# Will this change to a Trainium2 kernel pass its check?

The kernel runs 3 model parts in a row (ast, sdxl, stablelm) on the 8 cores of one Trainium2 chip. It is written with Tile and Bass and kept as a source tree under src/, which a build step joins into one file. The check builds it, runs it in the instruction-level simulator with the race detector on, and compares the outputs with a reference. The source before the change passes.

## The change

~~~diff
--- a/src/common/arena.py
+++ b/src/common/arena.py
@@ -76,6 +76,7 @@
     lm_mixT=(45440, 1536),
     lm_y=(46976, 2048),
     lm_mix_all=(49920, 6144),
+    lm_tail=(57600, 2048),
     lm_raw_k=(57600, 1536),
     lm_raw_q=(59136, 1536),
     lm_vT=(60672, 1536),
--- a/src/stablelm/attention.py
+++ b/src/stablelm/attention.py
@@ -5,7 +5,8 @@
 CHUNKS = ((0, 0), (LOCAL, PART), (288, 0), (480, 0))
 def score(k, p, h, t):
     nc, bank = k.nc, k.arena.banks[(0, 1, 5)[(2 * h + t) % 3]]
-    k.dve.wait(nc.tensor, p.sums[PAIRS + h // 2])
+    for tally, mark in p.sums[h // 2] + p.sums[PAIRS + h // 2]:
+        tally.wait(nc.tensor, mark)
     bank.claim(nc.tensor)
     q, near = p.Q[:, h, t * PART : (t + 1) * PART], (t + 1) * PART
     nc.tensor.matmul(bank.ap[:PART, :near], lhsT=q, rhs=p.K[:, h, :near], start=True, stop=False)
--- a/src/stablelm/heads.py
+++ b/src/stablelm/heads.py
@@ -63,17 +63,21 @@
     ins = nc.tensor.matmul(spun.ap[:, :LOCAL], lhsT=p.tables[:, :P], rhs=raw, start=True, stop=True)
     k.pe.wait(nc.vector, k.pe.tick(ins))
     if len(p.sums) >= 2:
-        k.dve.wait(nc.gpsimd, p.sums[-2])
+        for tally, mark in p.sums[-2]:
+            for eng in (nc.gpsimd, nc.vector):
+                tally.wait(eng, mark)
+    k.pool.wait(nc.gpsimd, k.pool.at)
     m = k.pool.tick(nc.gpsimd.tensor_tensor(turned[:], raw, p.cos[:], op=ALU.mult))
     s = p.spun[n % 2]
-    k.dve.wait(nc.vector, k.dve.tick(nc.vector.tensor_tensor(s[:], spun.ap[:, :LOCAL], p.sin[:], op=ALU.mult)))
+    spun_mark = k.dve.tick(nc.vector.tensor_tensor(s[:], spun.ap[:, :LOCAL], p.sin[:], op=ALU.mult))
     spun.give(k.dve)
-    k.pool.wait(nc.vector, m)
-    out = p.K if name == "k" else p.Q
-    for side in range(2):
+    out, marks = p.K if name == "k" else p.Q, []
+    for side, (eng, tally) in enumerate(((nc.vector, k.dve), (nc.gpsimd, k.pool))):
         rows = slice(side * HEAD, (side + 1) * HEAD)
-        k.dve.tick(nc.vector.tensor_tensor(out[:HEAD, 2 * b + side, :], turned[rows], s[rows], op=ALU.add))
-    p.sums.append(k.dve.at)
+        k.pool.wait(eng, m)
+        k.dve.wait(eng, spun_mark)
+        marks.append((tally, tally.tick(eng.tensor_tensor(out[:HEAD, 2 * b + side, :], turned[rows], s[rows], op=ALU.add))))
+    p.sums.append(marks)
 def turn_values(k, p, mark):
     nc, banks = k.nc, k.arena.banks
     k.act.wait(nc.tensor, mark)
@@ -89,7 +93,7 @@
         bank.give(tally)
 def far(k, p, name, src, dst):
     pool, ex = k.nc.gpsimd, k.exchange
-    for tally in (k.dve, k.act):
+    for tally in (k.dve, k.act, k.pool):
         tally.wait(pool, tally.at)
     flat = lambda t: t.rearrange("p h n -> p (h n)") if len(t.shape) == 3 else t.rearrange("p c h e -> p (c h e)")
     ex.send(name, lambda me, to: [(flat(src), flat(dst))] if me < DIE else [], distances=(DIE,))
--- a/src/stablelm/output.py
+++ b/src/stablelm/output.py
@@ -7,19 +7,32 @@
     k.exchange.send(f"lm_mix{b}", lambda me, to: [(p.mixT[:, b, :], p.mix_all[:, me % DIE, b, :])], distances=range(DIE))
     p.got["lm_mix", b] = k.exchange.got(f"lm_mix{b}")
 def project(k, p):
-    nc = k.nc
+    nc, (wide, narrow) = k.nc, k.arena.banks[0:2]
     tally, mark = p.got["lm_x"]
-    tally.wait(nc.vector, mark)
-    for t, ((first, n), bank) in enumerate(zip(ROWS, k.arena.banks[0:2])):
+    for eng in (nc.vector, nc.tensor):
+        tally.wait(eng, mark)
+    last = (PAIRS - 1, DIE - 1)
+    for t, ((first, n), bank) in enumerate(zip(ROWS, (wide, narrow))):
         bank.claim(nc.tensor)
+        if t == 1:
+            nc.tensor.matmul(bank.ap[:n, :OWN_COLS], lhsT=k.ident[:n, :n], rhs=p.xres[:n, t, :], start=True, stop=False)
         for b in range(PAIRS):
             tally, mark = p.got["lm_mix", b]
             tally.wait(nc.tensor, mark)
             for i in range(DIE):
-                lhsT, w = p.mix_all[:, i, b, first : first + n], chunk(k, "o", PAIRS * i + b)
-                ins = nc.tensor.matmul(bank.ap[:n, :OWN_COLS], lhsT=lhsT, rhs=w, start=(b, i) == (0, 0), stop=(b, i) == (PAIRS - 1, DIE - 1))
-        k.pe.wait(nc.vector, k.pe.tick(ins))
-        m = k.dve.tick(nc.vector.tensor_tensor(p.y[:n, t, :], bank.ap[:n, :OWN_COLS], p.xres[:n, t, :], op=ALU.add))
+                lhsT, w, tile = p.mix_all[:, i, b, first : first + n], chunk(k, "o", PAIRS * i + b), t * (i % 2)
+                start = (b, i) in (((0, 0),) if t == 0 else ((0, 1),))
+                stop = (b, i) in ((last,) if t == 0 else (last, (PAIRS - 1, DIE - 2)))
+                ins = nc.tensor.matmul(bank.ap[tile * n : (tile + 1) * n, :OWN_COLS], lhsT=lhsT, rhs=w, start=start, stop=stop)
+        m = k.pe.tick(ins)
+        if t == 0:
+            k.pe.wait(nc.vector, m)
+            other = p.xres[:n, t, :]
+        else:
+            k.pe.wait(nc.scalar, m)
+            k.act.wait(nc.vector, k.act.tick(nc.scalar.copy(p.tail[:n], bank.ap[n : 2 * n, :OWN_COLS])))
+            other = p.tail[:n]
+        m = k.dve.tick(nc.vector.tensor_tensor(p.y[:n, t, :], bank.ap[:n, :OWN_COLS], other, op=ALU.add))
         bank.give(k.dve)
         k.dve.wait(nc.gpsimd, m)
         send_rows(k, p, t, n)
--- a/src/stablelm/plan.py
+++ b/src/stablelm/plan.py
@@ -48,6 +48,7 @@
         self.mixT = a.shared("lm_mixT", [P, PAIRS, LOCAL], BF16)
         self.x_odd = a.shared("lm_x_odd", [OWN, Y_WIDTH], BF16)
         self.y = a.shared("lm_y", [P, 2, OWN_COLS], BF16)
+        self.tail = a.shared("lm_tail", [HEAD, OWN_COLS], F32)
         self.nmb, self.recs = a.kept("nmb", [P, HEADS, 2], BF16, tag="lm_nmb"), sdxl.maxima[2]
         self.rows = [k.nc.dram_tensor(f"y2_{t}", [n, WIDTH], BF16) for t, (_, n) in enumerate(OUT)]
         scratch = SHARED + SHARED_PLAN["scratch"][0] + 1024
~~~

## Review

Nothing has been printed yet beyond the change itself, which places lm_tail at 57600, splits the rotary sums over two engines and packs the narrow projection into two row halves of a bank. Which tensors does src/common/arena.py place near bytes 57600 to 59648?

~~~text
$ cat -n src/common/arena.py | sed -n '1,80p'
1	from src.common.dims import BANK, BF16, F32, P
2	from src.common.tally import Slot
3	RING = 91 * 1024
4	KEPT = RING
5	KEPT_PLAN = dict(
6	    ident=(0, 256),
7	    cols=(256, 1024),
8	    wide=(1280, 9216),
9	    x=(10496, 5120),
10	    xb=(15616, 5120),
11	    xn=(20736, 2560),
12	    hT=(23296, 1920),
13	    mix_in=(25216, 1920),
14	    stats=(27136, 192),
15	    small=(27328, 64),
16	    nm2=(27392, 64),
17	    nmb=(27456, 64),
18	    recs=(27520, 64),
19	    onehot=(27584, 1024),
20	    nmc=(28608, 64),
21	    nmcT=(28672, 1152),
22	    kvc=(29824, 832),
23	    lm_tables=(30656, 512),
24	    lm_cos=(31168, 384),
25	    lm_sin=(31840, 384),
26	    lm_masks=(32512, 512),
27	    idle=(33024, 1024),
28	    lm_shift=(34048, 32),
29	    token=(34112, 64),
30	)
31	KEPT_BYTES = 34176
32	SHARED = KEPT + KEPT_BYTES
33	SHARED_PLAN = dict(
34	    Q=(0, 3840),
35	    K=(3840, 7680),
36	    V=(11520, 3968),
37	    PT0=(15488, 4608),
38	    PT1=(20096, 4608),
39	    mixT=(24704, 2304),
40	    mixn0=(27008, 384),
41	    mixn1=(27392, 384),
42	    ast_hT=(49920, 4608),
43	    sdxl_hTq=(54528, 7680),
44	    scratch=(30336, 2304),
45	    KTc=(33280, 2560),
46	    Vs=(27776, 2560),
47	    Vc=(35840, 3840),
48	    mem=(57600, 4096),
49	    memT=(62208, 4096),
50	    q2=(7680, 3840),
51	    PTc=(39680, 3840),
52	    mix_tok=(27904, 2560),
53	    hT_all=(49920, 7680),
54	    sdxl_part=(21760, 7680),
55	    ast_hid=(39680, 4608),
56	    ast_part=(44288, 4608),
57	    ast_sums=(62208, 4608),
58	    sums_in=(39680, 10240),
59	    hid=(57600, 7680),
60	    act0=(65280, 768),
61	    act1=(66048, 768),
62	    lm_hT=(0, 3840),
63	    lm_xres=(3840, 2048),
64	    lm_K=(5888, 3072),
65	    lm_V=(8960, 2112),
66	    lm_K_far=(11520, 3072),
67	    lm_V_far=(14592, 2112),
68	    lm_Q=(16704, 3072),
69	    lm_wv=(29440, 10240),
70	    lm_t0=(39680, 768),
71	    lm_t1=(40448, 768),
72	    lm_spun0=(41216, 768),
73	    lm_spun1=(41984, 768),
74	    lm_PT0=(42752, 1344),
75	    lm_PT1=(44096, 1344),
76	    lm_mixT=(45440, 1536),
77	    lm_y=(46976, 2048),
78	    lm_mix_all=(49920, 6144),
79	    lm_raw_k=(57600, 1536),
80	    lm_raw_q=(59136, 1536),
~~~

The plan places lm_raw_k at 57600 for 1536 bytes and lm_raw_q at 59136 for 1536, so lm_tail at 57600 for 2048 would overlie both, besides mem, hid and sdxl_hTq. What does the unchanged rotary code in src/stablelm/heads.py read and write in lm_raw_k and lm_raw_q, and on which engines?

~~~text
$ cat -n src/stablelm/heads.py | sed -n '1,80p'
1	from src.common.chip import ARMS, rank_of
2	from src.common.dims import ACTF, ALU, BF16, DIE, HEAD, P
3	from src.common.exchange import ENGINES
4	from src.stablelm.config import LOCAL, PAIRS, PART, XN_CHUNKS
5	from src.stablelm.weights import NAMES, scaled
6	def bias_of(p, name, b):
7	    n = PAIRS * NAMES.index(name) + b
8	    return p.bias[:, n : n + 1]
9	def project(k, p, name, bank, b):
10	    nc = k.nc
11	    bank.claim(nc.tensor)
12	    for tally, mark in p.scaled[name]:
13	        tally.wait(nc.tensor, mark)
14	    out = bank.ap[:, :LOCAL].rearrange("p (r n) -> p r n", r=DIE)
15	    for c in range(XN_CHUNKS):
16	        w = scaled(k, p, name, c)
17	        ins = nc.tensor.matmul(out, lhsT=w[:, b * P : (b + 1) * P], rhs=p.hT_all[:, :, c, :], start=c == 0, stop=c == XN_CHUNKS - 1)
18	    m = k.pe.tick(ins)
19	    if b == PAIRS - 1:
20	        for i in range(2):
21	            k.stream.release(f"lm_{name}{i}", m)
22	    return m
23	def qkv(k, p):
24	    nc, banks = k.nc, k.arena.banks
25	    k.dve.wait(nc.scalar, p.bias_mark)
26	    for tally, mark in (p.h_own, p.got["lm_h"]):
27	        tally.wait(nc.tensor, mark)
28	    lag = None
29	    for b in range(PAIRS):
30	        m = evacuate(k, p, "k", b, banks[b % 2])
31	        if lag:
32	            rotate(k, p, *lag)
33	        lag = (b, "k", b, m)
34	    for b in range(PAIRS):
35	        bank = banks[4 + b % 2]
36	        k.pe.wait(nc.scalar, project(k, p, "v", bank, b))
37	        k.act.tick(nc.scalar.copy(p.vT[:, b, :], bank.ap[:, :LOCAL]))
38	        bank.give(k.act)
39	        if lag:
40	            rotate(k, p, *lag)
41	            lag = None
42	            far(k, p, "lm_K", p.K[0:HEAD], p.K_far[0:HEAD])
43	    v_mark = k.act.at
44	    for b in range(PAIRS):
45	        m = evacuate(k, p, "q", b, banks[b % 2])
46	        if b == 0:
47	            turn_values(k, p, v_mark)
48	            far(k, p, "lm_V", p.V[:PART], p.V_far[:PART])
49	        if lag:
50	            rotate(k, p, *lag)
51	        lag = (b, "q", b, m)
52	    p.lag = lag
53	def evacuate(k, p, name, b, bank):
54	    k.pe.wait(k.nc.scalar, project(k, p, name, bank, b))
55	    m = k.act.tick(k.nc.scalar.activation(p.raw[name][:, b, :], bank.ap[:, :LOCAL], ACTF.Identity, bias=bias_of(p, name, b)))
56	    bank.give(k.act)
57	    return m
58	def rotate(k, p, n, name, b, ready):
59	    nc, spun, turned, raw = k.nc, k.arena.banks[2 + n % 2], p.turned[n % 2], p.raw[name][:, b, :]
60	    k.act.wait(nc.tensor, ready)
61	    k.act.wait(nc.gpsimd, ready)
62	    spun.claim(nc.tensor)
63	    ins = nc.tensor.matmul(spun.ap[:, :LOCAL], lhsT=p.tables[:, :P], rhs=raw, start=True, stop=True)
64	    k.pe.wait(nc.vector, k.pe.tick(ins))
65	    if len(p.sums) >= 2:
66	        k.dve.wait(nc.gpsimd, p.sums[-2])
67	    m = k.pool.tick(nc.gpsimd.tensor_tensor(turned[:], raw, p.cos[:], op=ALU.mult))
68	    s = p.spun[n % 2]
69	    k.dve.wait(nc.vector, k.dve.tick(nc.vector.tensor_tensor(s[:], spun.ap[:, :LOCAL], p.sin[:], op=ALU.mult)))
70	    spun.give(k.dve)
71	    k.pool.wait(nc.vector, m)
72	    out = p.K if name == "k" else p.Q
73	    for side in range(2):
74	        rows = slice(side * HEAD, (side + 1) * HEAD)
75	        k.dve.tick(nc.vector.tensor_tensor(out[:HEAD, 2 * b + side, :], turned[rows], s[rows], op=ALU.add))
76	    p.sums.append(k.dve.at)
77	def turn_values(k, p, mark):
78	    nc, banks = k.nc, k.arena.banks
79	    k.act.wait(nc.tensor, mark)
80	    for c, (eng, tally) in enumerate(((nc.vector, k.dve), (nc.scalar, k.act))):
~~~

Lines 58 to 76 of src/stablelm/heads.py show the rotary chain before the change, with raw, turned and spun tiles; it writes K and Q from DVE at line 75. The change waits on p.sums entries as lists of tally and mark pairs in score. What does src/stablelm/attention.py read and wait for, and which banks does it use and hand back?

~~~text
$ cat -n src/stablelm/attention.py | sed -n '1,75p'
1	from src.common.dims import ACTF, ALU, AXIS, BF16, HEAD, P, SCALE
2	from src.stablelm.config import HEADS, LOCAL, PAIRS, PART
3	from src.stablelm.heads import rotate
4	from src.stablelm.output import share_mix
5	CHUNKS = ((0, 0), (LOCAL, PART), (288, 0), (480, 0))
6	def score(k, p, h, t):
7	    nc, bank = k.nc, k.arena.banks[(0, 1, 5)[(2 * h + t) % 3]]
8	    k.dve.wait(nc.tensor, p.sums[PAIRS + h // 2])
9	    bank.claim(nc.tensor)
10	    q, near = p.Q[:, h, t * PART : (t + 1) * PART], (t + 1) * PART
11	    nc.tensor.matmul(bank.ap[:PART, :near], lhsT=q, rhs=p.K[:, h, :near], start=True, stop=False)
12	    nc.tensor.matmul(bank.ap[:PART, near - PART : near], lhsT=k.ident[:, :PART], rhs=p.masks[:, 0, :PART], start=False, stop=True)
13	    tally, mark = p.got["lm_K"]
14	    tally.wait(nc.tensor, mark)
15	    ins = nc.tensor.matmul(bank.ap[:PART, near : near + LOCAL], lhsT=q, rhs=p.K_far[:, h, :], start=True, stop=True)
16	    k.pe.wait(nc.vector, k.pe.tick(ins))
17	    k.dve.tick(nc.vector.tensor_reduce(p.nmb[:PART, h, t : t + 1], bank.ap[:PART, : near + LOCAL], axis=AXIS.X, op=ALU.max, negate=True))
18	    bank.give(k.dve)
19	    p.maxima[h] = k.dve.at
20	def row(k, p, h):
21	    nc = k.nc
22	    bank = k.arena.banks[7]
23	    k.dve.wait(nc.tensor, p.maxima[h])
24	    bank.claim(nc.tensor)
25	    out = bank.ap[HEAD : HEAD + 1]
26	    for t in range(2):
27	        ins = nc.tensor.matmul(out[:, t * PART : (t + 1) * PART], lhsT=p.nmb[:PART, h, t : t + 1], rhs=k.ident[:PART, :PART], start=True, stop=True)
28	    k.pe.wait(nc.scalar, k.pe.tick(ins))
29	    p.rows_done[h] = k.act.tick(nc.scalar.copy(p.Q[HEAD : HEAD + 1, h, :], out[:, :LOCAL]))
30	    bank.give(k.act)
31	def probs(k, p, h):
32	    nc, pt = k.nc, p.PT[h % 2]
33	    k.act.wait(nc.tensor, p.rows_done[h])
34	    q, ident, mask = p.Q[:, h, :], k.ident[:, :PART], p.masks[:, 1, :PART]
35	    near, far = k.arena.banks[2 + h % 2], k.arena.banks[4]
36	    near.claim(nc.tensor)
37	    nc.tensor.matmul(near.ap[:PART, :LOCAL], lhsT=p.K[:, h, :PART], rhs=q, start=True, stop=False)
38	    nc.tensor.matmul(near.ap[:PART, :PART], lhsT=ident, rhs=mask, start=False, stop=True)
39	    last = near.ap[:PART, LOCAL : LOCAL + PART]
40	    nc.tensor.matmul(last, lhsT=p.K[:, h, PART:], rhs=q[:, PART:], start=True, stop=False)
41	    ins = nc.tensor.matmul(last, lhsT=ident, rhs=mask, start=False, stop=True)
42	    k.pe.wait(nc.scalar, k.pe.tick(ins))
43	    pt.claim(nc.scalar)
44	    n = LOCAL + PART
45	    k.act.tick(nc.scalar.activation(pt.ap[:PART, :n], near.ap[:PART, :n], ACTF.Exp, scale=SCALE))
46	    near.give(k.act)
47	    far.claim(nc.tensor)
48	    for c in range(2):
49	        ins = nc.tensor.matmul(far.ap[:PART, c * LOCAL : (c + 1) * LOCAL], lhsT=p.K_far[:, h, c * PART : (c + 1) * PART], rhs=q, start=True, stop=True)
50	    k.pe.wait(nc.scalar, k.pe.tick(ins))
51	    p.probs_done[h] = k.act.tick(nc.scalar.activation(pt.ap[:PART, n : n + 2 * LOCAL], far.ap[:PART, : 2 * LOCAL], ACTF.Exp, scale=SCALE))
52	    far.give(k.act)
53	def values(k, p, h):
54	    nc, width = k.nc, HEAD + 1
55	    k.act.wait(nc.tensor, p.probs_done[h])
56	    bank, pt = k.arena.banks[6], p.PT[h % 2]
57	    bank.claim(nc.tensor)
58	    if h == 0:
59	        tally, mark = p.got["lm_V"]
60	        tally.wait(nc.tensor, mark)
61	    for t in range(2):
62	        out = bank.ap[:PART, (2 * (h % 2) + t) * width : (2 * (h % 2) + t + 1) * width]
63	        chunks = [n for n in range(4) if n != 1 or t == 1]
64	        for n in chunks:
65	            col = CHUNKS[n][0] + t * PART - CHUNKS[n][1]
66	            v = (p.V, p.V_far)[n // 2][:, n % 2, h, :width]
67	            ins = nc.tensor.matmul(out, lhsT=pt.ap[:, col : col + PART], rhs=v, start=n == 0, stop=n == chunks[-1])
68	    m = k.pe.tick(ins)
69	    pt.give(k.pe)
70	    if h % 2 == 0:
71	        return
72	    k.pe.wait(nc.vector, m)
73	    b = h // 2
74	    src = bank.ap[:PART, : 4 * width].rearrange("t (h q e) -> t h q e", h=2, q=2)
75	    rec = p.recs[:PART, b % 2, :].rearrange("t (h q) -> t h q", h=2)
~~~

The arena's banks are Slot objects imported from src/common/tally.py at line 2 of src/common/arena.py. How are wait, tick, at, claim and give defined there?

~~~text
$ grep -rnE . src/common/tally.py
1:class Tally:
2:    def __init__(self, tc, name):
3:        self.sem = tc.alloc_semaphore(name)
4:        self.at = 0
5:        self.seen = {}
6:    def tick(self, ins, by=1):
7:        ins.then_inc(self.sem, by)
8:        self.at += by
9:        return self.at
10:    def expect(self, by):
11:        self.at += by
12:        return self.at
13:    def wait(self, eng, mark):
14:        if mark > self.seen.get(eng.engine, 0):
15:            eng.wait_ge(self.sem, mark)
16:            self.seen[eng.engine] = mark
17:class Slot:
18:    def __init__(self, ap):
19:        self.ap = ap
20:        self.credits = []
21:    def claim(self, eng):
22:        for tally, mark in self.credits:
23:            tally.wait(eng, mark)
24:        self.credits = []
25:    def give(self, tally, mark=None):
26:        self.credits.append((tally, tally.at if mark is None else mark))
~~~

src/common/tally.py lines 6 to 16 show a wait as a plain count with a per-engine skip, so a tally is safe where its increments come in order. Hazards opened: pool-tally increments, turned and spun reuse, K and Q readers, the tail bytes, the bank halves, PE completion order, lm_x waiters. The numbers that fix the row halves and the parity of rotations are not shown yet. What values do PAIRS, PART, LOCAL, ROWS and OWN_COLS have in src/stablelm/config.py?

~~~text
$ grep -rnE = src/stablelm/config.py
1:WIDTH = 2048
2:CHUNKS = 16
3:XN_CHUNKS = 10
4:POSITIONS = 320
5:OWN = 48
6:LOCAL = 192
7:PART = 96
8:OWN_COLS = 512
9:HEADS = 8
10:PAIRS = HEADS // 2
11:ROTARY = 8
12:EPS = 1e-6
13:ROWS = ((0, 128), (128, 64))
14:OUT = ((0, 128), (128, 64), (192, 128))
15:Y_WIDTH = 1280
16:NEVER = -(2.0**100)
~~~

The narrow projection now interleaves two accumulation groups in one bank, rows split in halves. Which pages speak of the start flag, the zero region, or accumulation groups of PSUM?

~~~text
$ grep -rnE 'zero.region|accumulat\w+ group|pending.zero|start=True|start_flag|accumulation flag' docs
(library or docs, not printed)
~~~

What do the values, mix and driver loops in the rest of src/stablelm/attention.py wait on after the scores?

~~~text
$ cat -n src/stablelm/attention.py | sed -n '72,135p'
72	    k.pe.wait(nc.vector, m)
73	    b = h // 2
74	    src = bank.ap[:PART, : 4 * width].rearrange("t (h q e) -> t h q e", h=2, q=2)
75	    rec = p.recs[:PART, b % 2, :].rearrange("t (h q) -> t h q", h=2)
76	    k.dve.wait(nc.vector, k.dve.tick(nc.vector.reciprocal(rec, src[:, :, :, HEAD])))
77	    for side in range(2):
78	        wide = rec[:, side, :].unsqueeze(2).to_broadcast([PART, 2, HEAD])
79	        k.dve.tick(nc.vector.tensor_tensor(p.mix[:PART, :, 2 * b + side, :], src[:, side, :, :HEAD], wide, op=ALU.mult))
80	    bank.give(k.dve)
81	    p.divided[b] = k.dve.at
82	def turn(k, p, b):
83	    nc, last = k.nc, b == PAIRS - 1
84	    k.dve.wait(nc.tensor, p.divided[b])
85	    bank = k.arena.banks[6]
86	    bank.claim(nc.tensor)
87	    out = bank.ap.bitcast(BF16)[:, 2 * 4 * (HEAD + 1) :]
88	    for t in range(2):
89	        src = p.mix[:PART, t, 2 * b : 2 * b + 2, :].rearrange("t h e -> t (h e)")
90	        ins = nc.tensor.transpose(out[:, t * PART : (t + 1) * PART], src, k.ident[:PART, :PART])
91	    m = k.pe.tick(ins)
92	    n = 2 * PAIRS + b
93	    bias, dst = p.bias[:, n : n + 1], p.mixT[:, b, :]
94	    if last:
95	        k.pe.wait(nc.vector, m)
96	        k.dve.tick(nc.vector.tensor_scalar(dst, out[:, :LOCAL], bias, None, ALU.add))
97	        bank.give(k.dve)
98	    else:
99	        k.pe.wait(nc.scalar, m)
100	        k.act.tick(nc.scalar.activation(dst, out[:, :LOCAL], ACTF.Identity, bias=bias))
101	        bank.give(k.act)
102	    share_mix(k, p, b)
103	def attention(k, p):
104	    nc = k.nc
105	    p.maxima, p.rows_done, p.probs_done, p.divided = {}, {}, {}, {}
106	    k.pool.wait(nc.tensor, k.pool.at)
107	    steps = [(h, t) for h in range(HEADS) for t in range(2)]
108	    def scores(n=1, warm=0):
109	        for step in steps[:n]:
110	            score(k, p, *step)
111	            k.warm(warm, k.arena.banks[6])
112	        del steps[:n]
113	    scores(3, warm=1)
114	    row(k, p, 0)
115	    scores(3)
116	    for h in range(HEADS):
117	        if h == 0:
118	            probs(k, p, 0)
119	            row(k, p, 1)
120	            rotate(k, p, *p.lag)
121	        elif h + 1 < HEADS:
122	            row(k, p, h + 1)
123	        if h > 0:
124	            probs(k, p, h)
125	        scores()
126	        if h > 0:
127	            values(k, p, h - 1)
128	        scores()
129	        if h > 2 and h % 2 == 1:
130	            turn(k, p, h // 2 - 1)
131	    k.warm(2, k.arena.banks[0])
132	    values(k, p, HEADS - 1)
133	    k.warm(2, k.arena.banks[0])
134	    turn(k, p, PAIRS - 1)
~~~

rotate runs in qkv and once in attention line 120. The bytes of lm_tail also carry mem and hid. Which lines of src drive the order of the sections, load mem or hid, and name apart tensors that may be written while stablelm runs?

~~~text
$ grep -rnE 'section\(|hand_over\(|output\.|lm_tail|\.mem\b|\.hid\b|\.raw\b|lm_y|attend\(|late=|apart' src
src/sdxl/layer.py:14:    attend(k, p, HEADS, window=39, before=lambda: memory.spread_values(k, p), gelu=False)
src/sdxl/mlp.py:49:                lhsT = p.hid[:, m, tb * P : (tb + 1) * P]
src/sdxl/plan.py:37:        self.mem = a.shared("mem", [MEM, MEM_CHUNKS * P], BF16)
src/sdxl/plan.py:53:        self.hid = a.shared("hid", [P, OWN_BLOCKS, 4 * OWN], BF16)
src/sdxl/plan.py:63:            Side("mem", lambda: k.side("mem", self.mem[:], k.ins["sdxl_mem"][:, :]), 4096),
src/sdxl/memory.py:26:            ins = nc.tensor.transpose(out[:, j * P : (j + 1) * P], p.mem[:, c * P : (c + 1) * P], k.ident[:])
src/schedule.py:27:        hand_over(k, y0_all, "y0", ranks=(0,))
src/schedule.py:28:        hand_over(k, y1_all, "y1", ranks=(0,))
src/schedule.py:29:    with section(k, "first", apart=(y0_all, y1_all), late=late):
src/schedule.py:54:    with section(k, "lm", apart=q.rows):
src/schedule.py:55:        lm.attend(k, q)
src/schedule.py:57:            hand_over(k, q.rows[t], f"lm_y{t}", ranks=(0,), eng=nc.gpsimd if t == 1 else nc.scalar)
src/common/section.py:6:def section(k, name, apart=(), also=(), late=lambda: None):
src/common/section.py:8:    done = {(fin.sem, 1): [t[:] for t in [*k.arena.placed, *also] if t not in apart] + [k.arena.psum[:]]}
src/common/section.py:12:        for t in [*k.arena.placed, *also, *(t for t in apart if t not in k.arena.placed)]:
src/common/section.py:19:def hand_over(k, tensor, name, ranks=range(CORES), eng=None):
src/common/arena.py:77:    lm_y=(46976, 2048),
src/common/mlp.py:69:            out = p.hid[:, m, cols]
src/common/attend.py:4:def attend(k, p, heads, window, before=None, gelu=True, v_bias=None):
src/ast/layer.py:33:        attend(k, p, HEADS, window=(22, 27)[i], v_bias=v_bias)
src/ast/mlp.py:32:        lhsT = p.hid[:, m, slot * OWN : (slot + 1) * OWN]
src/ast/plan.py:46:        self.hid = a.shared("ast_hid", [P, OWN_BLOCKS, DIE * OWN], BF16)
src/stablelm/output.py:31:        ex.send(f"lm_y{rows}", plan, distances=range(*dies))
src/stablelm/output.py:32:        ex.got(f"lm_y{rows}")
src/stablelm/layer.py:59:def attend(k, p):
src/stablelm/layer.py:61:    output.project(k, p)
src/stablelm/plan.py:42:        self.raw = {n: a.shared(f"lm_raw_{n}", [P, PAIRS, LOCAL], BF16) for n in ("q", "k")}
src/stablelm/plan.py:50:        self.y = a.shared("lm_y", [P, 2, OWN_COLS], BF16)
src/stablelm/heads.py:55:    m = k.act.tick(k.nc.scalar.activation(p.raw[name][:, b, :], bank.ap[:, :LOCAL], ACTF.Identity, bias=bias_of(p, name, b)))
src/stablelm/heads.py:59:    nc, spun, turned, raw = k.nc, k.arena.banks[2 + n % 2], p.turned[n % 2], p.raw[name][:, b, :]
~~~

In which sections of src/schedule.py do norm, project and attend run?

~~~text
$ cat -n src/schedule.py | sed -n '1,75p'
1	from concourse import mybir
2	from src.ast import layer as ast
3	from src.ast import plan as ast_plan
4	from src.common.chip import rank_of
5	from src.common.consts import identity
6	from src.common.core import Core
7	from src.common.dims import BF16, TOKENS
8	from src.common.norm import NormBuffers
9	from src.common.section import hand_over, section
10	from src.sdxl import layer as sdxl
11	from src.sdxl import memory
12	from src.sdxl import plan as sdxl_plan
13	from src.stablelm import layer as lm
14	from src.stablelm import plan as lm_plan
15	from src.stablelm.config import OUT
16	ROW_ORDER = (0, 2, 1)
17	def run(tc, ins, outs):
18	    nc = tc.nc
19	    k = Core(tc, ins, outs)
20	    k.norm = NormBuffers(k)
21	    y0_all = nc.dram_tensor("y0_all", [TOKENS, 768], BF16)
22	    y1_all = nc.dram_tensor("y1_all", [TOKENS, 1280], BF16)
23	    a = ast_plan.Plan(k)
24	    s = sdxl_plan.Plan(k, a)
25	    q = lm_plan.Plan(k, s)
26	    def late():
27	        hand_over(k, y0_all, "y0", ranks=(0,))
28	        hand_over(k, y1_all, "y1", ranks=(0,))
29	    with section(k, "first", apart=(y0_all, y1_all), late=late):
30	        k.stream.add(stream_order(k, a, s, q))
31	        k.stream.window(9)
32	        a.early.load(nc.scalar)
33	        a.cols.load(nc.scalar)
34	        q.load_table(k)
35	        k.start_warm()
36	        identity(k)
37	        k.norm.start(k)
38	        memory.constants(k, s)
39	        def warm():
40	            k.warm(10, k.arena.banks[5])
41	        def more_loads():
42	            s.cols.load(nc.sync)
43	            q.cols.load(nc.sync)
44	            q.load_angles(k, nc.sync)
45	        stages = [lambda: s.cols.turn(k.arena.banks[6]), *lm_plan.constants(k, q, *k.arena.banks[6:8])]
46	        ast.run(k, a, warm, more_loads, stages, s)
47	        sdxl.attention(k, s, a.y0, a.x_mark, lambda: ast.gather(k, a, y0_all))
48	        sdxl.rest(k, s, a.y0, lambda: lm.clear(k, q), lm.in_mlp(k, q))
49	        lm.norm(k, q)
50	        sdxl.gather(k, s, y1_all)
51	        lm.project(k, q)
52	    store(tc, outs[1], y1_all)
53	    store(tc, outs[0], y0_all)
54	    with section(k, "lm", apart=q.rows):
55	        lm.attend(k, q)
56	        for t in ROW_ORDER:
57	            hand_over(k, q.rows[t], f"lm_y{t}", ranks=(0,), eng=nc.gpsimd if t == 1 else nc.scalar)
58	        k.exchange.drain()
59	    for t, queue in zip(ROW_ORDER, (nc.sync, nc.scalar, nc.sync)):
60	        first, n = OUT[t]
61	        store(tc, outs[2][first : first + n, :], q.rows[t], queue)
62	    print("loads outside the windows:", k.stream.late)
63	def stream_order(k, a, s, q):
64	    return a.items(k, s.memory_items(k)) + sdxl_plan.weights(k) + lm_plan.weights(k)
65	def store(tc, out, src, queue=None):
66	    engines = [mybir.EngineType.SP] + [mybir.EngineType.Activation] * (queue is tc.nc.scalar)
67	    for arm in tc.SwitchCoreId(engines):
68	        if rank_of(arm) == 0:
69	            (queue or tc.nc.sync).dma_start(out=out[:, :], in_=src[: out.shape[0], :])
~~~

src/schedule.py lines 29 to 58 put norm and project in section first and attend in section lm, the last section with the arena, so mem and hid have no later load. docs/trainium-docs/memories/02-psum.md lines 124 to 169 say that on TRN2 a matmul with start=True clears the has_written bits, not the data, of the bank in which its output begins, on the 32-row quadrants it writes, and that the simulator, unless the matmul sets skip_group_check=True, raises on a start=True where an earlier group on that bank and quadrant has not stopped; n is 64 by ROWS, so halves are rows 0 to 63 and 64 to 127. Does the detector accept the interleaved halves and one increment for both, followed by ACT and DVE reads?

~~~text
$ cat -n docs/trainium-docs/memories/02-psum.md | sed -n '152,214p'
(library or docs, not printed)
~~~

docs/trainium-docs/memories/02-psum.md treats groups in different quadrants of a bank as independent; its line 210 says matmuls finish in the order of the program, but that for matmuls on distinct tiles the ends estimated by the profiler may depart from it and that it was not seen whether the PSUM writes do, and it refers to Part 3 of 01-tensor-engine.md. What does Part 3 there say of order between the even chain's last matmul and the increment on the odd chain's last one?

~~~text
$ cat -n docs/trainium-docs/engines/01-tensor-engine.md | sed -n '384,460p'
(library or docs, not printed)
~~~

Part 3 of docs/trainium-docs/engines/01-tensor-engine.md, line 405, reports from the traces of 11 runs that matmuls ended in the order of issue, so that one increment on the last tile is enough; line 406 adds that for matmuls of unequal length on distinct tiles the ends estimated by the profiler depart from that order, and that a single increment placed on the final matmul nevertheless came after every one, as judged by times alone, the starts having gone unread. No hazard found on the lines read fires; the detector's own code and Bass's partition checks were not read. Does the check agree that the changed kernel passes?

## Verdict

1. The change moves the side-1 rotary sum to gpsimd and splits the 64-row projection into two row halves of bank 1.
2. turned and spun: the old DVE-only guard of turned was p.sums[-2] on gpsimd. Now gpsimd and vector wait for both marks. PAIRS is 4, so parity continues from k to q and sums[-2] is the last user of the same buffer. Both sums wait for m and spun_mark.
3. K and Q: score waits for both marks of sums[h // 2] and sums[PAIRS + h // 2]; far adds k.pool.
4. k.pool count: gpsimd waits for k.pool.at before the product and for m before the sum. Every new mark is issued earlier, so no cycle appears.
5. lm_tail, 57600 to 59648, overlies lm_raw_k and lm_raw_q. Their PE and gpsimd readers precede ACT's copy through score's waits, PE order and k.pe. mem, hid and sdxl_hTq belong to section first.
6. Bank 1: rows 0 to 63 and 64 to 127 lie in different quadrants; each half has one start and one stop. This weighs most: one increment follows the odd chain's last matmul. 01-tensor-engine.md line 405 reports completion in issue order from the traces of 11 runs, with the reservation of line 406 on estimated ends.
7. xres: PE now waits on lm_x.
8. Open: Bass's check of a gpsimd partition shift was not read; the inputs share their start partition.

Forecast: passes.

## The check

~~~text
tile_stack_ast_sdxl_stablelm.py: 38 modules, 2449 lines
Relative error of output 0 in the simulator: 3.972e-03
Relative error of output 1 in the simulator: 4.804e-03
Relative error of output 2 in the simulator: 5.093e-03
1 passed
~~~

## What the pass rests on

The check agreed: one passed. The wait under consideration is score's wait on the gpsimd mark of the last rotation, which the k.pool wait of src/stablelm/attention.py (line 106 before the change) precedes. Which lines of src/stablelm now use p.sums or the k.pool tally, and could any other one order that gpsimd write before PE's read?

~~~text
$ grep -rnE 'sums\b|k\.pool|marks\.append|nc\.tensor, mark|rotate\(' src/stablelm
src/stablelm/output.py:21:            tally.wait(nc.tensor, mark)
src/stablelm/layer.py:20:    k.pool.wait(nc.gpsimd, k.pool.at)
src/stablelm/layer.py:24:                nc.gpsimd.wait_ge(k.pool.sem, k.pool.at + n)
src/stablelm/layer.py:25:                nc.gpsimd.memset(t, value).then_inc(k.pool.sem, 1)
src/stablelm/layer.py:27:            nc.gpsimd.sem_inc(k.pool.sem, 3)
src/stablelm/layer.py:28:    k.pool.expect(3)
src/stablelm/layer.py:36:    p.sums = []
src/stablelm/layer.py:38:    nc.gpsimd.sem_inc(k.pool.sem, 1)
src/stablelm/layer.py:39:    drained = k.pool.expect(1)
src/stablelm/layer.py:43:        k.pool.wait(eng, drained)
src/stablelm/plan.py:110:        k.pool.wait(k.nc.gpsimd, k.pool.at)
src/stablelm/plan.py:111:        k.pool.tick(emit())
src/stablelm/attention.py:8:    for tally, mark in p.sums[h // 2] + p.sums[PAIRS + h // 2]:
src/stablelm/attention.py:9:        tally.wait(nc.tensor, mark)
src/stablelm/attention.py:15:    tally.wait(nc.tensor, mark)
src/stablelm/attention.py:61:        tally.wait(nc.tensor, mark)
src/stablelm/attention.py:107:    k.pool.wait(nc.tensor, k.pool.at)
src/stablelm/attention.py:121:            rotate(k, p, *p.lag)
src/stablelm/heads.py:13:        tally.wait(nc.tensor, mark)
src/stablelm/heads.py:27:        tally.wait(nc.tensor, mark)
src/stablelm/heads.py:32:            rotate(k, p, *lag)
src/stablelm/heads.py:40:            rotate(k, p, *lag)
src/stablelm/heads.py:50:            rotate(k, p, *lag)
src/stablelm/heads.py:58:def rotate(k, p, n, name, b, ready):
src/stablelm/heads.py:65:    if len(p.sums) >= 2:
src/stablelm/heads.py:66:        for tally, mark in p.sums[-2]:
src/stablelm/heads.py:69:    k.pool.wait(nc.gpsimd, k.pool.at)
src/stablelm/heads.py:70:    m = k.pool.tick(nc.gpsimd.tensor_tensor(turned[:], raw, p.cos[:], op=ALU.mult))
src/stablelm/heads.py:75:    for side, (eng, tally) in enumerate(((nc.vector, k.dve), (nc.gpsimd, k.pool))):
src/stablelm/heads.py:77:        k.pool.wait(eng, m)
src/stablelm/heads.py:79:        marks.append((tally, tally.tick(eng.tensor_tensor(out[:HEAD, 2 * b + side, :], turned[rows], s[rows], op=ALU.add))))
src/stablelm/heads.py:80:    p.sums.append(marks)
src/stablelm/heads.py:83:    k.act.wait(nc.tensor, mark)
src/stablelm/heads.py:96:    for tally in (k.dve, k.act, k.pool):
~~~

In src/stablelm the tensor engine takes the last rotation's gpsimd mark in lines 8 and 9 of src/stablelm/attention.py; line 107 comes before the rotation at line 121 and so cannot cover it. Does the check fail on head 7 when score waits for the vector mark of each pair and not for the gpsimd one?

In score, the last rotation's gpsimd mark guards the tensor engine's read of Q rows 0 to 63 of head 7. Line 107 of src/stablelm/attention.py covers the gpsimd sums issued before it, but the last rotation runs at line 121, and its gpsimd sum writes head 7 of Q. With the vector mark alone, which comes from the write of head 6, nothing read orders the write of head 7 before the matmuls of score for head 7. The kernel should fail with a data race between gpsimd and the tensor engine on lm_Q.

~~~diff
--- a/src/stablelm/attention.py
+++ b/src/stablelm/attention.py
@@ -5,7 +5,7 @@
 CHUNKS = ((0, 0), (LOCAL, PART), (288, 0), (480, 0))
 def score(k, p, h, t):
     nc, bank = k.nc, k.arena.banks[(0, 1, 5)[(2 * h + t) % 3]]
-    for tally, mark in p.sums[h // 2] + p.sums[PAIRS + h // 2]:
+    for tally, mark in p.sums[h // 2][:1] + p.sums[PAIRS + h // 2][:1]:
         tally.wait(nc.tensor, mark)
     bank.claim(nc.tensor)
     q, near = p.Q[:, h, t * PART : (t + 1) * PART], (t + 1) * PART
~~~

The race detector likely raises RaceCondition between the gpsimd tensor_tensor at line 79 of src/stablelm/heads.py and a tensor-engine matmul of score that reads head 7 of lm_Q; the build likely succeeds.

~~~text
tile_stack_ast_sdxl_stablelm.py: 38 modules, 2449 lines
E   concourse.bass_interp.WorkerRaceCondition: Worker process crashed during simulation: 2 (exit code 1), 3 (exit code 1), 4 (exit code 1), 5 (exit code 1), 6 (exit code 1), 7 (exit code 1), 8 (exit code 1)
E   Worker 2 raised bass_rust.RaceCondition: Single-core race (core 1)
E   READ(timed_kernel/lm_Q_173) without proper synchronization with prior op WRITE(timed_kernel/lm_Q_173) which is Pool instruction #54, but this READ is only synchronized with Pool instructions through #53.
E   Prior Instruction I-20587 :  PL TensorTensor wait:S[dve_done]>=427 out=[dt.bfloat16@timed_kernel/lm_Q_173_set+1344:[[1536, 64], [1, 192]]] in=[dt.float32@timed_kernel/lm_t1_178_set+12288:[[192, 64], [1, 192]], dt.float32@timed_kernel/lm_spun1_180_set+12288:[[192, 64], [1, 192]]] op=AluOpType.add  update:S[pool_done]++1 layer=timed_kernel
E   Current Instruction I-20991 :  PE Matmult out=[dt.float32@psum_set+2560:[[4096, 96], [1, 96]]] in=[dt.bfloat16@timed_kernel/lm_K_172_set+1344:[[1536, 128], [1, 96]], dt.bfloat16@timed_kernel/lm_Q_173_set+1344:[[1536, 128], [1, 96]]] start_tensor_calc=True stop_tensor_calc=False tile_size=(128, 128) tile_position=(0, 0)  layer=timed_kernel
E   Prior WRITE AP: PhysicalAccessPattern(ap=[[1536, 64], [1, 192]], offset=1344, dtype=dt.bfloat16, dynamic_ap_info=None, memref='timed_kernel/lm_Q_173', memsetref='timed_kernel/lm_Q_173_set', shape_register=None, bass_ap=None)
E   Current READ AP: PhysicalAccessPattern(ap=[[1536, 128], [1, 96]], offset=1344, dtype=dt.bfloat16, dynamic_ap_info=None, memref='timed_kernel/lm_Q_173', memsetref='timed_kernel/lm_Q_173_set', shape_register=None, bass_ap=None)
E   Shadow view of prior WRITE:2445
E   Shadow view of current READ:2528
E   Prior Instruction Traceback:
E     File "test_sim_stack_ast_sdxl_stablelm.py", line 1161, in test_tile_stack_ast_sdxl_stablelm
E       _rtest()
E     File "test_sim_stack_ast_sdxl_stablelm.py", line 867, in test_tile_stack_ast_sdxl_stablelm
E       _ret = tile_stack_ast_sdxl_stablelm_kernel(tc, ins, outs)
E     File "src/main.py:35, in tile_stack_ast_sdxl_stablelm_kernel
E       schedule__run(tc, ins, outs)
E     File "src/schedule.py:55, in schedule__run
E       stablelm_layer__attend(k, q)
E     File "src/stablelm/layer.py:60, in stablelm_layer__attend
E       stablelm_attention__attention(k, p)
E     File "src/stablelm/attention.py:121, in stablelm_attention__attention
E       stablelm_heads__rotate(k, p, *p.lag)
E     File "src/stablelm/heads.py:79, in stablelm_heads__rotate
E       marks.append((tally, tally.tick(eng.tensor_tensor(out[:common_dims__HEAD, 2 * b + side, :], turned[rows], s[rows], op=common_dims__ALU.add))))
E   Current Instruction Traceback:
E     File "test_sim_stack_ast_sdxl_stablelm.py", line 1161, in test_tile_stack_ast_sdxl_stablelm
E       _rtest()
E     File "test_sim_stack_ast_sdxl_stablelm.py", line 867, in test_tile_stack_ast_sdxl_stablelm
E       _ret = tile_stack_ast_sdxl_stablelm_kernel(tc, ins, outs)
E     File "src/main.py:35, in tile_stack_ast_sdxl_stablelm_kernel
E       schedule__run(tc, ins, outs)
E     File "src/schedule.py:55, in schedule__run
E       stablelm_layer__attend(k, q)
E     File "src/stablelm/layer.py:60, in stablelm_layer__attend
E       stablelm_attention__attention(k, p)
E     File "src/stablelm/attention.py:126, in stablelm_attention__attention
E       scores()
E     File "src/stablelm/attention.py:111, in scores
E       stablelm_attention__score(k, p, *step)
E     File "src/stablelm/attention.py:12, in stablelm_attention__score
E       nc.tensor.matmul(bank.ap[:stablelm_config__PART, :near], lhsT=q, rhs=p.K[:, h, :near], start=True, stop=False)
E   caused by RuntimeError: in instruction I-20991: OpDebugInfo(OpDebugInfoData { op_name: None, tensorizer_id: None, filename: Some("tile_stack_ast_sdxl_stablelm.py"), lineno: Some(2002), bass_funcname: Some("stablelm_attention__score"), kernel_name: Some("test_tile_stack_ast_sdxl_stablelm:timed_kernel"), 
E   (The other workers' errors are in this exception's `raised`, and on stderr.)
1 failed
~~~

## Why

In src/stablelm/heads.py, rotate now writes one head of each pair from the vector engine and the other from gpsimd, so score in src/stablelm/attention.py waits on dve_done and pool_done marks. The last rotation, at line 121, follows the pool_done wait at line 107, which cannot cover it. With both marks the check passed; with score's gpsimd marks removed, the run raised RaceCondition: a score matmul read head 7 of lm_Q, synchronized with Pool through instruction #53, while the write was #54. The runs do not isolate the split projection, lm_tail's bytes or the waits inside rotate.

In these runs, score's reads of lm_Q held where the tensor engine had waited for each engine that wrote the pair's sums, and failed at head 7 where its waits stopped short of gpsimd's write.

Read before the verdict: src/common/arena.py:1-80, src/stablelm/heads.py:1-80, src/stablelm/attention.py:1-75, src/stablelm/attention.py:72-135, src/schedule.py:1-75, docs/trainium-docs/memories/02-psum.md:152-214, docs/trainium-docs/engines/01-tensor-engine.md:384-460.
